# Will this change to a Trainium2 kernel pass its check?

The kernel runs 3 model parts in a row (pythia, gemma, granited) on the 8 cores of one Trainium2 chip. It is written with Tile and Bass and kept as a source tree under src/, which a build step joins into one file. The check builds it, runs it in the instruction-level simulator with the race detector on, and compares the outputs with a reference. The source before the change passes.

## The change

~~~diff
--- a/src/common/plan.py
+++ b/src/common/plan.py
@@ -64,8 +64,9 @@
     "granited: kv_raw kv s0 small s1 s2 s3 s4 s5 s6 const recv act xm gain recv2 xt",
     "gemma: down1 hid3 wo zr out mine tok first xs x1,"
     "granited: kv_raw kv s0 small s1 s2 s3 s4 s5 s6 s7 const recv act xm gain recv2 xt",
-    "gemma: out tok first xs x1, granited: kv_raw kv s0 small s1 s2 s3 s4 s5 s6 s7 s8 s9 rows s10 s11 s12 s13 s14 const"
+    "gemma: out mine tok first xs x1, granited: kv_raw kv s0 small s1 s2 s3 s4 s5 s6 s7 s8 s9 s10 s12 s13 s14 const"
     " recv act xm gain recv2 xt, shared: shared",
+    "granited: kv_raw kv s0 small s1 s2 s3 s4 s5 s6 s7 s8 s9 rows s10 s11 s12 s13 s14 const recv act xm gain recv2 xt",
 )
 BANKS = {
     "pythia": {
@@ -76,10 +77,11 @@
     "gemma": {
         "xT": (0, 1, 6), "k": (2,), "v": (3,), "rot": (7,), "q": (4, 5),
         "scores": (2, 7, 6, 6), "probs": (3, 1, 1, 1), "mix": (3, 7, 7, 7),
-        "gain": (0, 2), "warm": (4, 5, 5, 5), "row": (1,), "y": (2, 3), "mean_y": (0,), "mean_x": (6,), "x1T": (0, 7),
-        "r2": (6,), "unit": (4, 5, 2, 3), "unit_relay": (2, 3, 4, 5, 0, 1), "down": (6, 7), "mean_z": (0,),
+        "gain": (0, 2), "warm": (4, 5, 5, 5), "row": (*9 * (1,), 0, 0, 0), "y": (2, 3), "mean_y": (0,), "mean_x": (6,), "x1T": (0, 7),
+        "r2": (6,), "unit": (4, 5, 2, 3), "unit_relay": (2, 3, 4, 5, 0, 1), "mean_z": (4,),
+        "down": (6, 7, 6, 7, 5, 0, 5, 0),
     },
-    "granited": {"s": (6,), "kt": (5, 0), "mm": (1, 2, 3), "small": (4,)},
+    "granited": {"s": (6,), "kt": (5, 0, 5, 0, 6, 7, 6, 7, 5, 0, 5, 0), "mm": (1, 2, 3), "small": (4,)},
 }
 def check():
     for line in LIVE:
--- a/src/gemma/down.py
+++ b/src/gemma/down.py
@@ -1,48 +1,43 @@
 from src.common.base import ALU, F32, P
 from src.common.exchange import open_block, row_halves
 from src.common.handover import store
-from src.common.matmul import accumulate
+from src.common.matmul import accumulating
 from src.common.vector import add_scaled, times
 from src.gemma.config import COLS, D, NG, NT
 from src.gemma.consts import row_gain
 from src.gemma.oproj import my_share, scale, share
 from src.gemma.plan import allocate_down
+NEXT = 32
+STEP = 6
 ORDER = [(r, g, j) for some in (range(3), (3,)) for g in range(NG) for r in some for j in range(3)]
 def partial(k, t, half):
-    z = k.bank("down", [P, COLS])
-    accumulate(k.nc, z[:], [(k.hid[t, g][:, r, j, :], k.w_down[9 * r + 3 * g + j][half]) for r, g, j in ORDER])
-    return z
+    return [(k.hid[t, g][:, r, j, :], k.w_down[9 * r + 3 * g + j][half]) for r, g, j in ORDER]
 def product(k, t):
     nc, send, z = k.nc, k.z_send[t % 2], k.zg[t % 2]
-    nc.scalar.copy(send[:], partial(k, t, 0)[:])
+    steps = range(STEP - 1, len(ORDER), STEP)
+    ps = k.bank("down", [P, COLS])
+    yield from accumulating(nc, ps[:], partial(k, t, 0), steps)
+    nc.scalar.copy(send[:], ps[:])
     k.ex_out.to_mate(lambda rank: k.z_recv[t][:], lambda rank: send[:], k.z_recv[t])
-    nc.vector.tensor_tensor(out=z[:], in0=partial(k, t, 1)[:], in1=k.z_recv[t][:], op=ALU.add)
+    ps = k.bank("down", [P, COLS])
+    yield from accumulating(nc, ps[:], partial(k, t, 1), steps)
+    nc.vector.tensor_tensor(out=z[:], in0=ps[:], in1=k.z_recv[t][:], op=ALU.add)
     my_share(k, t, "z", z[:])
-    k.last_part = times(nc, z[:], z[:], k.g_m2[:])
+    times(nc, z[:], z[:], k.g_m2[:])
 def finish(k, t):
     add_scaled(k.nc, k.out_mine[t][:], k.zg[t % 2][:], scale(k, t, "z"), k.x1[:, t, :])
-    rows = k.out_rows[t]
-    if t:
-        k.ex_out.root(rows, k.out_mine[t][:], lambda rank: rows[:, rank, :])
-    else:
-        k.ex_out.all_gather(row_halves(lambda rank, part: rows[part, rank, :], k.out_mine[t]), rows, 32)
+    rows, mine, n = k.out_rows[t], k.out_mine[t], 0 if t else NEXT
+    if n:
+        k.ex_out.all_gather(row_halves(lambda rank, part: rows[part, rank, :], mine[0:n]), rows[0:n], n // 2)
+    k.ex_out.root(rows[n:P], mine[n:P], lambda rank: rows[n:P, rank, :])
 def store_tile(k, t):
     store(k, k.nc.sync, slice(P * t, P * t + P), slice(0, D), k.out_rows[t][:].rearrange("p r c -> p (r c)"))
 def next_rows(k):
-    return k.out_rows[0][0:32].rearrange("p r c -> p (r c)")[:, 0:2048]
-def down(k):
+    return k.out_rows[0][0:NEXT].rearrange("p r c -> p (r c)")[:, 0:2048]
+def begin(k):
     k.map.free("xs")
     k.g_m2 = row_gain(k, k.map.tile("xs", "g_m2", [P, COLS], F32), 1)
     allocate_down(k)
-    k.ex_out = open_block(k, "gemma_out", [k.rows["z"], *k.z_recv, *k.out_rows], 3 * NT, 6)
-    for t in range(NT):
-        product(k, t)
-        share(k, t, "z")
-        if t:
-            finish(k, t - 1)
-        else:
-            k.ex_hid.settle()
-        yield
-def finish_last(k):
-    finish(k, NT - 1)
+    k.ex_out = open_block(k, "gemma_out", [k.rows["z"], *k.z_recv, *k.out_rows], 3 * NT + 1, 6)
+    return [product(k, t) for t in range(NT)]
 
--- a/src/granited/attention.py
+++ b/src/granited/attention.py
@@ -37,11 +37,10 @@
                 out = ps[32 * j : 32 * j + 32, c, 0:129]
                 blockwise(k.nc, out, qx[rows, lo : lo + 32], kt[rows, b, 0:129], i == 0, i == 7)
     return ps
-def projections(k, l, xt, gain, wkv, beside_norm):
+def projections(k, l, xt, gain, wkv):
     v, s, c = k.nc.vector, k.nc.scalar, k.const
     g = gram(k, xt)
     xg, parts = scaled_input(k, xt, gain, g, BATCH)
-    wkv = beside_norm() or wkv
     (wq,) = of(k, l, "wq")
     ps, ms = qkv_matmuls(k, xg, wq, wkv, lambda: mean_square(k, parts, c["ones"][:]))
     r = rstd(k, ms)
@@ -88,11 +87,12 @@
                     first, last = (cc, h, i) == (0, 0, 0), (cc, h, i) == (1, 1, 3)
                     blockwise(k.nc, mix[32 * j : 32 * j + 32, :], probs, values, first, last)
     return mix
-def attention(k, l, xt, gain, wkv, beside_norm=lambda: None):
+def attention(k, l, xt, gain, wkv):
     v, s, t = k.nc.vector, k.nc.scalar, k.nc.tensor
-    qkv, r = projections(k, l, xt, gain, wkv, beside_norm)
+    qkv, r = projections(k, l, xt, gain, wkv)
     s_ps = scores(k)
     vx = new_values(k, qkv, r)
+    behind(k, l, "scores")
     bias, sums, pn, tot, rinv, pr = (small(k, name, 1) for name in ("bias", "sums", "pn", "tot", "rinv", "pr"))
     row_shift(k.nc, bias[:], s_ps[:, :, 0:129])
     p = act(k, "p", [128, 2, 128])
@@ -116,6 +116,5 @@
     k.loads.advance(gate)
     mg = k.recv["mg", l % 2]
     k.ex.all_gather(lambda rank: [(mg[64 * g0 : 64 * g0 + 64, rank, :], send[:, g0, :]) for g0 in range(2)], mg, 32)
-    behind(k, l, "mix")
     return mg
 
--- a/src/granited/layers.py
+++ b/src/granited/layers.py
@@ -9,37 +9,34 @@
 from src.granited.keys import BLOCKS, join_kv, key_blocks
 from src.granited.mlp import down, mlp
 from src.granited.residual import add_and_gather, finish, open_output, project_out, transpose_own
-def constants(k):
+def prepare(k):
     build_early(k)
     build_patterns(k)
     zero_backgrounds(k)
-def prepare(k):
-    constants(k)
     k.gains = transpose_rows(k, k.gain_rows[:], "const", "gains")
+    build_rotations(k)
+    build_late(k)
     yield
     key_blocks(k, 0, BLOCKS[:2])
-    yield
     key_blocks(k, 0, BLOCKS[2:])
+    k.loads.advance()
+    k.wkv = join_kv(k, 0)
 def take_input(k, x):
-    own_columns(k, k.own[:], x, OWN)
-    k.xt = transpose_rows(k, x, "xt", "xt_in")
     k.gain_a = gain_tile(k, "g_a", 0)
-def first_attention(k):
     k.ex = open_block(k, "granited", list(k.recv.values()), 4 * LAYERS - 1, 2)
     k.nc.scalar.preload_act_table(ACTF.Sqrt)
-    def beside_norm():
-        wkv = join_kv(k, 0)
-        build_rotations(k)
-        return wkv
-    mg = attention(k, 0, k.xt, k.gain_a, None, beside_norm)
+    k.xt = transpose_rows(k, x, "xt", "xt_in")
+    own_columns(k, k.own[:], x, OWN)
+def first_layer(k):
+    mg = attention(k, 0, k.xt, k.gain_a, k.wkv)
     k.xr = transpose_own(k)
-    build_late(k)
-    return mg
+    behind_attention(k, 0, mg)
 def layer(k, l):
     gain = gain_tile(k, "g_a", l)
     wkv = join_kv(k, l)
     behind_attention(k, l, attention(k, l, k.xt, gain, wkv))
 def behind_attention(k, l, mg):
+    behind(k, l, "mix")
     gain = gain_tile(k, "g_m", l)
     ps = project_out(k, l, mg)
     k.xr = add_and_gather(k, ps, k.xr, k.recv["xm", l % 2])
@@ -47,12 +44,14 @@
     if l == LAYERS - 1:
         open_output(k)
     hg = mlp(k, l, k.recv["xm", l % 2], gain)
+    behind(k, l, "hid")
     if l + 1 < LAYERS:
         key_blocks(k, l + 1, BLOCKS[:2])
     ps = down(k, l, hg)
     if l + 1 < LAYERS:
         k.xt = k.recv["xa", l % 2]
         k.xr = add_and_gather(k, ps, k.xr, k.xt)
+        behind(k, l, "out")
         key_blocks(k, l + 1, BLOCKS[2:])
     else:
         finish(k, ps, k.xr)
--- a/src/granited/loads.py
+++ b/src/granited/loads.py
@@ -2,7 +2,7 @@
 from src.common.stream import Batches, Load, whole
 from src.granited.config import E, HID, KCH, LAYERS, OWN
 from src.granited.plan import place
-PLAN = (2, 3, 3, 0, 1, 0, 1, 1, 2, 3, 3, 3, 3, 3, 3, 2)
+PLAN = (2, 3, 3, 1, 1, 1, 2, 5, 2, 3, 3, 3, 2, 2)
 def tile(k, name, layer, shape):
     region = place(name, layer)
     k.map.free(region)
--- a/src/granited/plan.py
+++ b/src/granited/plan.py
@@ -6,7 +6,7 @@
 SLOTS = (
     (0, 1, 2, 3, 4, 5, 6, 0, 1, 2),
     (3, 7, 4, 5, 6, 0, 1, 2, 8, 9),
-    (10, 11, 12, 13, 14, 3, 7, 4, 5, 6),
+    (10, 12, 13, 14, 11, 3, 7, 4, 5, 6),
 )
 def place(name, layer):
     return f"s{SLOTS[layer][UNITS.index(name)]}"
--- a/src/schedule.py
+++ b/src/schedule.py
@@ -2,15 +2,16 @@
 from src.common.relay import Relay
 from src.gemma import loads as gemma_loads
 from src.gemma import plan as gemma_plan
-from src.gemma.down import down, finish_last, next_rows, store_tile
+from src.gemma.down import begin as down_begin, finish, next_rows, store_tile
 from src.gemma.gate_up import later_groups
 from src.gemma.heads import first_pair, first_tile, fold_gains, k_and_v, open_kv, second_pair
 from src.gemma.middle import first_group, late_attention
+from src.gemma.oproj import share
 from src.granited import loads as granited_loads
 from src.granited import plan as granited_plan
 from src.granited.config import LAYERS
 from src.granited.consts import load_small
-from src.granited.layers import behind_attention, first_attention, layer, prepare, take_input
+from src.granited.layers import first_layer, layer, prepare, take_input
 from src.pythia import loads as pythia_loads
 from src.pythia import plan as pythia_plan
 from src.pythia.down import down as pythia_down
@@ -57,25 +58,29 @@
     load_small(k)
     k.loads.advance()
     later_groups(g, k.loads.advance)
-    tiles, steps = down(g), prepare(k)
-    run(tiles, 1)
-    k.loads.advance(g.last_part)
+    k.loads.advance()
+    (p0, p1, p2, p3), steps = down_begin(g), prepare(k)
+    run(p0)
+    g.ex_hid.settle()
     run(steps, 1)
-    run(tiles, 1)
-    run(steps, 1)
-    k.loads.advance(g.last_part)
-    store_tile(g, 0)
-    run(tiles, 1)
+    run(p1, 2)
+    share(g, 0, "z")
+    run(p1, 4)
     run(steps)
-    k.loads.advance(g.last_part)
-    store_tile(g, 1)
-    run(tiles)
-    k.loads.advance(g.last_part)
+    finish(g, 0)
+    run(p1)
     take_input(k, next_rows(g))
-    k.behind_send[0, "mix"] = [lambda: finish_last(g)]
-    k.behind_send[0, "x"], k.behind_send[1, "mix"] = [lambda: store_tile(g, 2)], [lambda: store_tile(g, 3)]
-    behind_attention(k, 0, first_attention(k))
-    g.ex_out.settle()
+    k.behind_send = {
+        (0, "scores"): [lambda: share(g, 1, "z"), lambda: run(p2, 1)],
+        (0, "mix"): [lambda: run(p2, 4), lambda: finish(g, 1), lambda: run(p2, 1), lambda: store_tile(g, 0)],
+        (0, "x"): [lambda: run(p2)],
+        (0, "hid"): [lambda: run(p3, 1), lambda: share(g, 2, "z"), lambda: run(p3, 5), lambda: store_tile(g, 1)],
+        (0, "out"): [lambda: run(p3, 4), lambda: finish(g, 2), lambda: run(p3), k.loads.advance],
+        (1, "scores"): [lambda: share(g, 3, "z")],
+        (1, "mix"): [lambda: finish(g, 3), lambda: store_tile(g, 2)],
+        (1, "hid"): [lambda: store_tile(g, 3), g.ex_out.settle],
+    }
+    first_layer(k)
     return k
 def schedule(program, ins, outs):
     p = pythia_stages(program, ins["pythia"], outs[0])
~~~

## Review

The change moves parts of the gemma down projection behind granited steps and alters memory lines, banks and load batches. What do the LIVE lines, sizes and bank rules in src/common/plan.py say before the change?

~~~text
$ cat -n src/common/plan.py | sed -n '1,80p'
1	SBUF_BYTES = 212480
2	ALIGN = 32
3	def stack(at, **sizes):
4	    out = {}
5	    for name, size in sizes.items():
6	        assert size % ALIGN == 0, (name, size)
7	        out[name] = (at, size)
8	        at += size
9	    assert at <= SBUF_BYTES, (out, at)
10	    return out
11	REGIONS = {
12	    "shared": stack(210688, shared=1792),
13	    "pythia": {
14	        **stack(0, wup=51200, hmT=20480, head=89600),
15	        **stack(161280, att=28960, hid=10240, mix=3072, early=4480, late=2656),
16	        **stack(0, res=10560, part0=5120),
17	        **stack(16384, y=20480),
18	        **stack(64512, part1=5120, spare=4096),
19	        **stack(94720, dn=66560, recv=20480, sum=7680),
20	    },
21	    "gemma": {
22	        **stack(36864, w_qkv=18432, xT0=9216, xT1=9216, wo=9216, wr=9216, w0=24576, qkv=18432, mixT=16384, q=8192),
23	        **stack(184320, low=5920, att=12384),
24	        **stack(159744, h2=18432, yg=4608),
25	        **stack(0, w1=24576),
26	        **stack(135168, w2=24576),
27	        **stack(36864, hid0=9216, hid1=9216, hid2=9216, hid3=9216),
28	        **stack(190240, x1T=4096, mlp=8288, tok=928, first=2176, xs=2304, x1=2656),
29	        **stack(24576, down1=12288),
30	        **stack(159744, out=18432),
31	        **stack(82944, mine=9216),
32	        **stack(112896, zr=3840),
33	    },
34	    "granited": {
35	        **stack(116736, kv_raw=4096, kv=4096, s0=8192, small=2048),
36	        **stack(0, s1=8192, s2=8192, s3=8192),
37	        **stack(135168, s4=8192, s5=8192, s6=8192),
38	        **stack(36864, act=6144, xm=2048),
39	        **stack(46080, gain=2048, recv2=3968, xt=1024),
40	        **stack(55296, s7=8192),
41	        **stack(64512, s8=8192),
42	        **stack(24576, s9=8192, rows=4096),
43	        **stack(73728, s10=8192, s11=8192),
44	        **stack(92160, s12=8192, s13=8192, s14=8192),
45	        **stack(178176, recv=6144, const=18304),
46	        **stack(184320, gain_rows=4096),
47	    },
48	}
49	LIVE = (
50	    "pythia: wup hmT head att hid mix early late",
51	    "pythia: wup hmT dn att hid mix early late",
52	    "pythia: res part0 y part1 spare dn recv sum hid mix late, gemma: w_qkv wo wr first",
53	    "pythia: res part0 y part1 spare recv sum late, gemma: w_qkv first xT0 wo wr w0 qkv mixT q att xs",
54	    "pythia: y, gemma: w_qkv first xT0 xT1 h2 wo wr w0 qkv mixT q low att xs",
55	    "gemma: w_qkv first xT1 h2 yg wo wr w0 qkv mixT q low att tok xs x1",
56	    "gemma: w1 hid0 hid1 hid2 hid3 h2 yg wo wr w0 mixT low x1T mlp tok first xs x1",
57	    "gemma: w1 down1 hid0 hid1 hid2 hid3 h2 wo wr w0 w2 low x1T mlp tok first xs x1, granited: kv_raw kv s0 small,"
58	    "shared: shared",
59	    "gemma: down1 hid0 hid1 hid2 hid3 wo w0 out mine tok first xs x1,"
60	    "granited: kv_raw kv s0 small s1 s2 s3 s4 s5 s6 const recv",
61	    "gemma: down1 hid1 hid2 hid3 wo zr out mine tok first xs x1,"
62	    "granited: kv_raw kv s0 small s1 s2 s3 s4 s5 s6 const recv act xm",
63	    "gemma: down1 hid2 hid3 wo zr out mine tok first xs x1,"
64	    "granited: kv_raw kv s0 small s1 s2 s3 s4 s5 s6 const recv act xm gain recv2 xt",
65	    "gemma: down1 hid3 wo zr out mine tok first xs x1,"
66	    "granited: kv_raw kv s0 small s1 s2 s3 s4 s5 s6 s7 const recv act xm gain recv2 xt",
67	    "gemma: out tok first xs x1, granited: kv_raw kv s0 small s1 s2 s3 s4 s5 s6 s7 s8 s9 rows s10 s11 s12 s13 s14 const"
68	    " recv act xm gain recv2 xt, shared: shared",
69	)
70	BANKS = {
71	    "pythia": {
72	        "warm": (3,), "ga": (6,), "rot": (2,), "norm": (4, 5, 6, 7), "norm3": (6, 7, 6), "qkv": (0, 1, 2, 3, 4, 5),
73	        "qkt": (0, 1, 5, 6), "scores": (2,), "probs": (3,), "values": (7,), "mix": (6,), "bup": (6,),
74	        "up": (4, 5, 0, 1), "down": (0, 1, 2, 3), "sums": (4, 5),
75	    },
76	    "gemma": {
77	        "xT": (0, 1, 6), "k": (2,), "v": (3,), "rot": (7,), "q": (4, 5),
78	        "scores": (2, 7, 6, 6), "probs": (3, 1, 1, 1), "mix": (3, 7, 7, 7),
79	        "gain": (0, 2), "warm": (4, 5, 5, 5), "row": (1,), "y": (2, 3), "mean_y": (0,), "mean_x": (6,), "x1T": (0, 7),
80	        "r2": (6,), "unit": (4, 5, 2, 3), "unit_relay": (2, 3, 4, 5, 0, 1), "down": (6, 7), "mean_z": (0,),
~~~

The regions place zr at 112896 for 3840 bytes and s14 from 108544 to 116736, and mine at 82944 overlaps s11 at 81920. Where do z_send, z_recv, zg, out_mine and out_rows lie?

~~~text
$ cat -n src/gemma/plan.py | sed -n '76,110p'
76	def allocate_hidden(k, tiles):
77	    for t in tiles:
78	        for g in range(NG):
79	            k.hid[t, g] = k.map.tile(f"hid{t}", f"hid{t}{g}", [P, N_CORES // 2, 3, P])
80	def allocate_down(k):
81	    m = k.map
82	    k.out_rows = m.tiles("out", "out_rows", NT, [P, N_CORES, COLS])
83	    k.out_mine = m.tiles("mine", "out_mine", NT, [P, COLS])
84	    k.zg, k.z_send = (m.tiles("mine", name, 2, [P, COLS], F32) for name in ("zg", "z_send"))
85	    k.z_recv = [*m.tiles("zr", "z_recv", NT - 1, [P, COLS], F32), m.tile("xs", "z_recv_last", [P, COLS], F32)]
86	    k.row["z"], k.rows["z"] = m.tile("mine", "row_z", [P, P], F32), m.tile("mine", "rows_z", [P, P], F32)
~~~

The new PLAN has 14 entries against 16: which loads, and in which order, does granited/loads.py issue?

~~~text
$ cat -n src/granited/loads.py | sed -n '1,70p'
1	from functools import partial
2	from src.common.stream import Batches, Load, whole
3	from src.granited.config import E, HID, KCH, LAYERS, OWN
4	from src.granited.plan import place
5	PLAN = (2, 3, 3, 0, 1, 0, 1, 1, 2, 3, 3, 3, 3, 3, 3, 2)
6	def tile(k, name, layer, shape):
7	    region = place(name, layer)
8	    k.map.free(region)
9	    out = k.streamed[name, layer] = k.map.tile(region, f"{name}_{layer}", [128] + shape)
10	    return out
11	def of(k, layer, *names):
12	    return [k.streamed[name, layer] for name in names]
13	def rows(k, name, l):
14	    return k.ins[name][l].rearrange("(p c) n -> p c n", c=KCH)
15	def wq(k, l):
16	    return [whole(tile(k, "wq", l, [KCH, 256]), rows(k, "w_q", l))]
17	def wkv(k, l):
18	    for name in ("wk", "wv"):
19	        k.streamed[name, l] = k.map.turn("kv_raw", name, [128, KCH, E], n=1)
20	    return [whole(k.streamed[name, l], rows(k, "w_" + name[1], l)) for name in ("wk", "wv")]
21	def kc(k, l):
22	    src = k.ins["k_past"][l].rearrange("b o (q s) e -> (b o q) s e", q=4)
23	    out = tile(k, "kc", l, [64 * E])
24	    return [Load([out], [(out[:].rearrange("p (s e) -> p s e", e=E), src)])]
25	def vc(k, l):
26	    src = k.ins["v_past"][l].rearrange("(b1 b2) o (p c) e -> (b2 o p) b1 (c e)", b2=2, c=4)
27	    return [whole(tile(k, "vc", l, [16, 4 * E]), src)]
28	def wo(k, l):
29	    return [whole(tile(k, "wo", l, [KCH, OWN]), k.ins["w_o"][l].rearrange("(c p) n -> p c n", p=128))]
30	def wgu(k, l, quarter):
31	    out, chunks = tile(k, f"wgu{quarter}", l, [2, 4, HID]), slice(4 * quarter, 4 * quarter + 4)
32	    return [Load([out], [(out[:, i], rows(k, name, l)[:, chunks, :]) for i, name in enumerate(("w_gate", "w_up"))])]
33	def wd(k, l, a):
34	    src = k.ins["w_down"][l].rearrange("(a p c) n -> a p c n", a=2, c=KCH)
35	    return [whole(tile(k, f"wd{a}", l, [KCH, OWN]), src[a])]
36	def batches(k):
37	    units = [partial(kc, k, 0)]
38	    for l in range(LAYERS):
39	        units += [partial(load, k, l) for load in (wkv, wq, vc, wo)]
40	        units += [partial(wgu, k, l, quarter) for quarter in range(4)]
41	        units += [partial(wd, k, l, a) for a in range(2)]
42	        units += [partial(kc, k, l + 1)] * (l + 1 < LAYERS)
43	    return Batches(k.stream, "granited", units, PLAN)
~~~

Both PLAN lists sum to 33 units; units run kc0, then wkv, wq, vc, wo, four wgu, two wd, next kc. What is UNITS, so which unit takes which slot, and where do the other granited tiles lie?

~~~text
$ cat -n src/granited/plan.py | sed -n '1,80p'
1	from src.common.arena import Map
2	from src.common.base import F32
3	from src.common.layer import Layer
4	from src.granited.config import BATCH, D, KCH, KT_PITCH, LAYERS, OWN
5	UNITS = ("kc", "wq", "vc", "wo", "wgu0", "wgu1", "wgu2", "wgu3", "wd0", "wd1")
6	SLOTS = (
7	    (0, 1, 2, 3, 4, 5, 6, 0, 1, 2),
8	    (3, 7, 4, 5, 6, 0, 1, 2, 8, 9),
9	    (10, 11, 12, 13, 14, 3, 7, 4, 5, 6),
10	)
11	def place(name, layer):
12	    return f"s{SLOTS[layer][UNITS.index(name)]}"
13	def begin(program, ins, out):
14	    k = Layer(program, Map(program.arena, "granited"), ins, out)
15	    m, c, k.streamed, k.behind_send = k.map, {}, {}, {}
16	    k.gain_rows = m.tile("gain_rows", "gain_rows", [2 * LAYERS, D])
17	    for name, shape in (
18	        ("kt", [BATCH, KT_PITCH]), ("angles", [2, 32]), ("mask", [BATCH]), ("ones", [128]),
19	        ("rot_q0", [128]), ("rot_q1", [128]), ("rot_k", [128]),
20	        ("qx", [BATCH * 32 + 32]), ("ptx", [4, 16 * 32 + 32]), ("keep", [2, 64]),
21	        ("swap", [2, 2, 32]), ("full", [128]), ("rep_m", [4, BATCH]),
22	    ):
23	        c[name] = m.tile("const", name, [128] + shape)
24	    c["wide"], c["one"] = m.tile("const", "wide", [1, 2, 4, 32]), m.tile("const", "one", [1, 1])
25	    c["cs"] = m.tile("const", "cos_sin", [128, 2], F32)
26	    k.own = m.tile("const", "x_own", [BATCH, OWN])
27	    k.const = c
28	    k.recv = {}
29	    for name, region, shape in (
30	        ("mg", "recv", [8, 2 * BATCH]), ("xm", "xm", [KCH, BATCH]), ("hg", "recv", [2, KCH * BATCH]),
31	        ("xa", "recv2", [KCH, BATCH]),
32	    ):
33	        for l in range(2):
34	            k.recv[name, l] = m.tile(region, f"{name}_{l}", [128] + shape)
35	    return k
~~~

Slots: layer 1 uses s3, s7, s4 to s6, s0 to s2, s8, s9, layer 2 s10 to s14, then s3, s7 and s4 to s6. The calls of advance decide which batch meets which gate: where do they and behind stand in granited/attention.py?

~~~text
$ cat -n src/granited/attention.py | sed -n '1,80p'
1	from src.common.base import ACTF, ALU, BF16, F32
2	from src.common.matmul import accumulate, blockwise
3	from src.common.order import apart
4	from src.common.softmax import exp_rows, row_shift
5	from src.common.vector import add_scaled
6	from src.granited.config import BATCH, E, GRP, KCH
7	from src.granited.loads import of
8	from src.granited.norm import gram, mean_square, rstd, scaled_input, small
9	def behind(k, l, what):
10	    for step in k.behind_send.get((l, what), ()):
11	        step()
12	def act(k, name, shape, dtype=BF16):
13	    return k.map.turn("act", name, shape, dtype, n=1)
14	def qkv_matmuls(k, xg, wq, wkv, between):
15	    ps = k.bank("mm", [128, 3, BATCH])
16	    for c in range(KCH):
17	        for j in range(2):
18	            w = wq[:, c, 128 * j : 128 * j + 128]
19	            blockwise(k.nc, ps[:, j, :], w, xg[:, c, :], c == 0 and j == 0, c == KCH - 1)
20	    mid = between()
21	    accumulate(k.nc, ps[:, 2, :], [(wkv[:, c, :], xg[:, c, :]) for c in range(KCH)], first=False, skip_group_check=True)
22	    return ps, mid
23	def rotate(k, qkv):
24	    ps = k.bank("mm", [128, GRP, BATCH])
25	    ps_k = k.bank("small", [128, BATCH])
26	    for g in range(GRP):
27	        blockwise(k.nc, ps[:, g, :], k.const[f"rot_q{g % 2}"][:], qkv[:, g // 2, :], g == 0, True)
28	    k.last_rotated = accumulate(k.nc, ps_k[:], [(k.const["rot_k"][:], qkv[:, 2, :])])
29	    return ps, ps_k
30	def scores(k):
31	    qx, kt, ps = k.const["qx"], k.const["kt"], k.bank("s", [128, 2, 512])
32	    for i in range(8):
33	        for j in range(4):
34	            for c in range(2):
35	                b, rows = 8 * j + i, slice(64 * c, 64 * c + 64)
36	                lo = 32 * b - 4 * i
37	                out = ps[32 * j : 32 * j + 32, c, 0:129]
38	                blockwise(k.nc, out, qx[rows, lo : lo + 32], kt[rows, b, 0:129], i == 0, i == 7)
39	    return ps
40	def projections(k, l, xt, gain, wkv, beside_norm):
41	    v, s, c = k.nc.vector, k.nc.scalar, k.const
42	    g = gram(k, xt)
43	    xg, parts = scaled_input(k, xt, gain, g, BATCH)
44	    wkv = beside_norm() or wkv
45	    (wq,) = of(k, l, "wq")
46	    ps, ms = qkv_matmuls(k, xg, wq, wkv, lambda: mean_square(k, parts, c["ones"][:]))
47	    r = rstd(k, ms)
48	    qkv = act(k, "qkv", [128, 3, BATCH])
49	    s.copy(qkv[:], ps[:])
50	    s.preload_act_table(ACTF.Exp)
51	    rot, rot_k = rotate(k, qkv)
52	    if l == 0:
53	        k.loads.advance(k.last_rotated)
54	    v.tensor_mul(
55	        c["qx"][:, 0 : 32 * BATCH].rearrange("p (b f) -> p b f", f=32)[:, :, 0:GRP],
56	        rot[:].rearrange("p g b -> p b g"), r[:].unsqueeze(2).to_broadcast([128, BATCH, GRP]),
57	    )
58	    v.tensor_mul(c["kt"][:, :, 128:129], rot_k[:].unsqueeze(2), r[:].unsqueeze(2))
59	    return qkv, r
60	def new_values(k, qkv, r):
61	    vrep = act(k, "vrep", [128, BATCH, GRP])
62	    spread = lambda t: t.unsqueeze(2).to_broadcast([64, BATCH, GRP])
63	    k.nc.gpsimd.tensor_mul(vrep[64:128], spread(qkv[64:128, 2, :]), spread(r[64:128, :]))
64	    vx = k.bank("small", [128, E], BF16)
65	    k.nc.tensor.transpose(vx[:], vrep[64:128].rearrange("p b g -> p (b g)"), k.consts.ident[64:128, 64:128])
66	    return vx
67	def spread_probs(k, p):
68	    v, s, t, ident, ptx = k.nc.vector, k.nc.scalar, k.nc.tensor, k.consts.ident, k.const["ptx"]
69	    blocks = ptx[:, :, 0 : 16 * 32].rearrange("p a (b f) -> p a b f", f=32)
70	    for cc in range(2):
71	        pt = k.bank("mm", [128, 2, 128], BF16)
72	        for h in range(2):
73	            for b2 in range(2):
74	                t.transpose(pt[64 * b2 : 64 * b2 + 64, h, :], p[:, cc, 64 * h : 64 * h + 64], ident[:])
75	        src = pt[:].rearrange("p h (b x g) -> p h b x g", x=2, g=GRP)
76	        even = v.tensor_copy(blocks[0:64, 2 * cc : 2 * cc + 2, :, 0:4], src[0:64, :, :, 0])
77	        odd = s.copy(blocks[64:128, 2 * cc : 2 * cc + 2, :, 4:8], src[64:128, :, :, 1])
78	        apart(k.tc, odd, even, "one PSUM bank, but different quadrants")
79	def value_matmuls(k, vc):
80	    ptx, mix = k.const["ptx"], k.bank("mm", [128, E])
~~~

The exchange steps are moved too: how are share, scale and my_share built in gemma/oproj.py, and which bank and tiles do they use?

~~~text
$ cat -n src/gemma/oproj.py | sed -n '1,80p'
1	from src.common.base import P
2	from src.common.matmul import accumulating, transposed
3	from src.common.norms import gain, rstd_pow, square_sum
4	from src.common.vector import add_scaled, times
5	from src.gemma.config import COLS, EPS, ROOT_D
6	MEANS = "yxz"
7	def my_share(k, t, n, values):
8	    i = MEANS.index(n)
9	    square_sum(k.nc, values, k.junk[:, 0 : values.shape[1]], ROOT_D, k.tok[t]["mine"][:, i : i + 1])
10	def share(k, t, n):
11	    nc, i = k.nc, MEANS.index(n)
12	    ps = k.bank("row", [1, P])
13	    nc.tensor.matmul(ps[:], k.tok[t]["mine"][:, i : i + 1], k.consts.ident32[:], start=True, stop=True)
14	    row = k.row[n][32 * t : 32 * t + 1, :]
15	    nc.scalar.copy(row, ps[:])
16	    block = k.ex_out if n == "z" else k.ex_mix
17	    block.everyone(k.rows[n][32 * t : 32 * t + 8, :], row, "R p q -> S (R p) q")
18	def output_projection(k, t):
19	    y = k.bank("y", [P, COLS])
20	    yield from accumulating(k.nc, y[:], [(k.mixT[t][:, i // 2, i % 2, :], k.wo[:, i, :]) for i in range(16)], (7,))
21	    my_share(k, t, "y", y[:])
22	    times(k.nc, k.yg[t][:], y[:], k.g_a2[:])
23	def scale(k, t, n):
24	    nc, eight = k.nc, slice(32 * t, 32 * t + 8)
25	    ps = k.bank("mean_" + n, [P, 1])
26	    nc.tensor.matmul(ps[:], k.rows[n][eight, :], k.consts.ones32[eight, 0:1], start=True, stop=True)
27	    r = k.tok[t]["r"][:, 2 * MEANS.index(n) : 2 * MEANS.index(n) + 2]
28	    nc.vector.tensor_scalar_add(r[:, 0:1], ps[:], EPS)
29	    rstd_pow(k, r[:, 1:2], r[:, 0:1])
30	    return r[:, 1:2]
31	def residual(k, t):
32	    r = scale(k, t, "y")
33	    add_scaled(k.nc, k.x1[:, t, :], k.yg[t][:], r, k.xs[:, t, :])
34	    my_share(k, t, "x", k.x1[:, t, :])
35	def mlp_input(k, t):
36	    nc = k.nc
37	    main = k.x1[:, t, 0:256].rearrange("p (m j) -> p j m", j=2)
38	    rest = k.x1[:, t, 256:288].rearrange("p (m j) -> p j m", j=2)
39	    ps = transposed(k, "x1T", [P, 2, P], [main[:, j, :] for j in range(2)])
40	    ps_rest = transposed(k, "x1T", [16, 2, P], [rest[:, j, :] for j in range(2)])
41	    a, b = k.x1T[t]
42	    for j in range(2):
43	        gain(nc, "dve", a[:, j, :], ps[:, j, :], k.gm[:, j : j + 1])
44	    k.ex_h.everyone(k.h_main[t][:].rearrange("p (R j) q -> p R j q", j=2), a[:], "R p j q -> S p R j q")
45	    for j in range(2):
46	        k.last_x1T = nc.vector.tensor_scalar_mul(b[:, j, :], ps_rest[:, j, :], k.gr[:, j : j + 1])
47	    k.ex_h.everyone(k.h_rest[t][:], b[:], "R i j q -> S (R i) j q")
48	def mlp_scale(k, t):
49	    r = scale(k, t, "x")
50	    yield
51	    gain(k.nc, "dve", k.diag[:], k.consts.ident32[:], r)
52	    yield
53	    ps = k.bank("r2", [P, P])
54	    k.nc.tensor.matmul(ps[:], k.consts.ones32[:], k.diag[:], start=True, stop=True)
55	    k.nc.vector.tensor_copy(k.r2[:, t, :], ps[:])
~~~

The open block has a tile list, a count 3 * NT + 1 and a 6: what do open_block, to_mate and settle do with them?

~~~text
$ cat -n src/common/exchange.py | sed -n '1,80p'
1	import concourse.bass as bass
2	from src.common.base import GROUP, N_CORES
3	from src.common.routes import BY_XOR, TO_ROOT, arms, engines, route
4	RING = 59
5	class Exchange:
6	    def __init__(self, tc):
7	        self.tc, self.blocks = tc, []
8	def open_block(k, name, outs, arrivals, lanes):
9	    blocks = k.exchange.blocks
10	    blocks.append(Block(k.exchange.tc, name, outs, arrivals, lanes, first=not blocks))
11	    return blocks[-1]
12	class Block:
13	    def __init__(self, tc, name, outs, arrivals, lanes, first):
14	        self.tc = tc
15	        n = RING if first else arrivals + lanes
16	        self.block = tc.collective(replica_groups=GROUP, shared_outs=[o[:] for o in outs], sems=n, stream=name)
17	        self.cc = self.block.__enter__()
18	        slots = list(self.cc.sems)[n - arrivals - lanes :]
19	        self.arrivals, self.lanes = slots[:arrivals], slots[arrivals:]
20	        self.unread = []
21	        self.expected = {}
22	    def arrival(self):
23	        sem = self.arrivals.pop(0)
24	        self.expected[id(sem)] = 0
25	        return sem
26	    def landed(self, sem, acquire):
27	        return self.cc.wait_inc(sem, self.expected.pop(id(sem)), acquire=[a[:] for a in acquire])
28	    def _lane(self):
29	        lane = self.lanes.pop(0)
30	        self.lanes.append(lane)
31	        while any(u[0] is lane for u in self.unread):
32	            self.settle_oldest()
33	        return lane
34	    def settle_oldest(self):
35	        lane = self.unread[0][0]
36	        mine = [u for u in self.unread if u[0] is lane]
37	        self.unread = [u for u in self.unread if u[0] is not lane]
38	        count = sum(u[1] for u in mine)
39	        sources = [source for u in mine for source in u[2]]
40	        self.cc.wait_inc(lane, count, acquire_for_writing=sources, block_collective=True)
41	    def settle(self, keep=0):
42	        while len(self.unread) > keep:
43	            self.settle_oldest()
44	    def release(self, tile):
45	        while any(source.tensor.name == tile[:].tensor.name for u in self.unread for source in u[2]):
46	            self.settle_oldest()
47	    def _sent(self, lane, count, sources):
48	        if self.block is not None:
49	            self.block.__exit__(None, None, None)
50	            self.block = None
51	        self.unread.append((lane, count, sources))
52	    def broadcast(self, dst, src, to=None, **pattern):
53	        arrived, lane = to or self.arrivals.pop(0), self._lane()
54	        inc = self.cc.remote_dma_broadcast_einops(dst, src, remote_sem=arrived, local_sem=lane, **pattern)
55	        self._sent(lane, self.tc.nc.gpsimd.remote_dma_broadcast_local_sem_inc, [src])
56	        if to is None:
57	            self.cc.wait_inc(arrived, inc, acquire=[dst])
58	        else:
59	            self.expected[id(to)] += inc
60	    def everyone(self, dst, src, pattern):
61	        self.broadcast(dst, src, repeat=pattern)
62	    def direct(self, sends, landing, packets=None):
63	        arrived, lane = self.arrivals.pop(0), self._lane()
64	        due, sent = [], set()
65	        for rank, chip in arms(self.tc):
66	            due = due or arriving(sends, chip)
67	            mine = [(route(chip[rank], chip[to], mask), chip[to], dst, src) for to, mask, dst, src in sends(rank, chip)]
68	            self.cc.remote_dma_fused([transfer(*one, arrived, packets) for one in mine], local_sem=lane)
69	            sent.add(sum(engines(mask) for mask, *_ in mine))
70	            if len(set(due)) > 1 and due[rank]:
71	                self.cc.wait_inc(arrived, due[rank], acquire=[landing[:]])
72	        (count,) = sent
73	        self._sent(lane, count, [src for *_, src in mine])
74	        if len(set(due)) == 1:
75	            self.cc.wait_inc(arrived, due[0], acquire=[landing[:]])
76	    def to_mate(self, dst, src, landing):
77	        self.direct(lambda rank, chip: [(rank ^ 1, None, dst(rank), src(rank))], landing)
78	    def pair(self, slots, src, landing):
79	        two = lambda rank: ((rank ^ 1, 0x00FF), (rank, 0xFF00))
80	        self.direct(lambda rank, chip: [(to, mask, slots[rank & 1], src) for to, mask in two(rank)], landing)
~~~

The layer calls behind at more places: what stood in granited/layers.py before the change, and where does behind stand there?

~~~text
$ cat -n src/granited/layers.py | sed -n '1,75p'
1	from src.common.base import ACTF
2	from src.common.exchange import open_block
3	from src.common.handover import own_columns
4	from src.granited.attention import attention, behind
5	from src.granited.config import LAYERS, OWN
6	from src.granited.consts import (
7	    build_early, build_late, build_patterns, build_rotations, gain_tile, transpose_rows, zero_backgrounds,
8	)
9	from src.granited.keys import BLOCKS, join_kv, key_blocks
10	from src.granited.mlp import down, mlp
11	from src.granited.residual import add_and_gather, finish, open_output, project_out, transpose_own
12	def constants(k):
13	    build_early(k)
14	    build_patterns(k)
15	    zero_backgrounds(k)
16	def prepare(k):
17	    constants(k)
18	    k.gains = transpose_rows(k, k.gain_rows[:], "const", "gains")
19	    yield
20	    key_blocks(k, 0, BLOCKS[:2])
21	    yield
22	    key_blocks(k, 0, BLOCKS[2:])
23	def take_input(k, x):
24	    own_columns(k, k.own[:], x, OWN)
25	    k.xt = transpose_rows(k, x, "xt", "xt_in")
26	    k.gain_a = gain_tile(k, "g_a", 0)
27	def first_attention(k):
28	    k.ex = open_block(k, "granited", list(k.recv.values()), 4 * LAYERS - 1, 2)
29	    k.nc.scalar.preload_act_table(ACTF.Sqrt)
30	    def beside_norm():
31	        wkv = join_kv(k, 0)
32	        build_rotations(k)
33	        return wkv
34	    mg = attention(k, 0, k.xt, k.gain_a, None, beside_norm)
35	    k.xr = transpose_own(k)
36	    build_late(k)
37	    return mg
38	def layer(k, l):
39	    gain = gain_tile(k, "g_a", l)
40	    wkv = join_kv(k, l)
41	    behind_attention(k, l, attention(k, l, k.xt, gain, wkv))
42	def behind_attention(k, l, mg):
43	    gain = gain_tile(k, "g_m", l)
44	    ps = project_out(k, l, mg)
45	    k.xr = add_and_gather(k, ps, k.xr, k.recv["xm", l % 2])
46	    behind(k, l, "x")
47	    if l == LAYERS - 1:
48	        open_output(k)
49	    hg = mlp(k, l, k.recv["xm", l % 2], gain)
50	    if l + 1 < LAYERS:
51	        key_blocks(k, l + 1, BLOCKS[:2])
52	    ps = down(k, l, hg)
53	    if l + 1 < LAYERS:
54	        k.xt = k.recv["xa", l % 2]
55	        k.xr = add_and_gather(k, ps, k.xr, k.xt)
56	        key_blocks(k, l + 1, BLOCKS[2:])
57	    else:
58	        finish(k, ps, k.xr)
~~~

The w_down tiles are read by p2 and p3, which now run inside layer 0 of granited: in which regions does gemma/loads.py place them?

~~~text
$ cat -n src/gemma/loads.py | sed -n '1,80p'
1	from functools import partial
2	from concourse import bass
3	from src.common.base import N_CORES, P
4	from src.common.stream import Batches, Load, in_steps, whole
5	from src.gemma.config import COLS
6	def projections(k):
7	    rows = lambda name: k.ins[name].rearrange("(p k) c -> p k c", p=P)
8	    k_and_v = [in_steps(k.wk, rows("w_k"), 6), in_steps(k.wv, rows("w_v"), 6)]
9	    return [whole(k.ga_raw, k.ins["g_a"].rearrange("(p k) -> p k", p=P)), *k_and_v, in_steps(k.wq, rows("w_q"), 6)]
10	def tables(k):
11	    parts = [(k.rot_raw[:, i, :, :], k.ins[n].rearrange("(t p) e -> p t e", p=P)) for i, n in enumerate(("cos", "sin"))]
12	    return [Load([k.rot_raw], parts)]
13	def small_gains(k):
14	    rows = [(k.g2_raw[:, i, :], k.ins[n].rearrange("(o c) -> o c", o=1)) for i, n in enumerate(("g_a2", "g_m2"))]
15	    main, rest = k.ins["g_m"][0:256], k.ins["g_m"][256:288]
16	    return [
17	        Load([k.g2_raw], rows),
18	        whole(k.gm_raw, main.rearrange("(p j) -> p j", j=2)),
19	        whole(k.gr_raw, rest.rearrange("(i j) -> i j", j=2)),
20	    ]
21	def output_weights(k):
22	    return [in_steps(k.wo, k.ins["w_o"].rearrange("(k p) c -> p k c", p=P), 2)]
23	def rest(k, name):
24	    w, pieces = k.w_rest[name], []
25	    for r in range(N_CORES):
26	        rows = k.ins[name][COLS * r + 256 : COLS * (r + 1), :].rearrange("(i j) c -> i j c", j=2)
27	        pieces.append((w[16 * r : 16 * r + 16, :, :], rows))
28	    return [Load([w], pieces)]
29	def main_rows(k, name, g, step):
30	    if (name, g) not in k.w_all:
31	        k.w_all[name, g] = k.map.tile(f"w{g}", f"{name}{g}", [P, 16, 384])
32	    w, cols = k.w_all[name, g], slice(384 * g, 384 * (g + 1))
33	    dst = w[:].rearrange("p (R j) c -> p R j c", j=2)
34	    src = k.ins[name].rearrange("(R q) c -> R q c", q=COLS)[:, 0:256, cols].rearrange("R (p j) c -> p R j c", j=2)
35	    pieces = [(r, j) for r in range(0, N_CORES, step) for j in range(2)]
36	    return [Load([w], [(dst[:, r : r + step, j, :], src[:, r : r + step, j, :]) for r, j in pieces])]
37	def down(k, region, count):
38	    k.map.free(region)
39	    rows, loads = k.ins["w_down"].rearrange("(n i p) c -> n p i c", p=P, i=2), []
40	    own = (k.rank(k.nc.sync) & 1) * COLS
41	    for _ in range(count):
42	        n = len(k.w_down) // 2
43	        w = k.map.tile(region, f"w_down{n}", [P, 2, 2, COLS])
44	        k.w_down += [(w[:, 0, i, :], w[:, 1, i, :]) for i in range(2)]
45	        loads.append(Load([w], [(w[:, h], rows[n][:, :, bass.ds(at, COLS)]) for h, at in enumerate((COLS - own, own))]))
46	    return loads
47	def batches(k):
48	    gate_up = lambda g, step: [partial(main_rows, k, name, g, step) for name in ("w_gate", "w_up")]
49	    first = [partial(projections, k), partial(small_gains, k), partial(output_weights, k)]
50	    first += [partial(rest, k, "w_gate"), partial(rest, k, "w_up")]
51	    units = [partial(tables, k), *gate_up(0, 2), *gate_up(1, 8), *gate_up(2, 8)]
52	    units += [partial(down, k, *place) for place in (("wo", 4), ("down1", 5), ("w0", 9))]
53	    return Batches(k.stream, "gemma", first + units, (5, 1, 2, 2, 4, 1))
~~~

The mlp of granited calls its own bank and advance: which banks and load gates stand in granited/mlp.py?

~~~text
$ cat -n src/granited/mlp.py | sed -n '1,80p'
1	from src.common.base import ACTF, ALU, BF16, F32
2	from src.common.exchange import row_halves
3	from src.common.matmul import blockwise
4	from src.granited.attention import act
5	from src.granited.config import BATCH, KCH, LAYERS
6	from src.granited.loads import of
7	from src.granited.norm import gram, mean_square, rstd, scaled_input, small
8	def gate_up(k, xg, wgu, between):
9	    ps = k.bank("mm", [128, 2, 128])
10	    for c in range(KCH):
11	        for q in range(4):
12	            w = wgu[c // 4][:, :, c % 4, q::4]
13	            blockwise(k.nc, ps[32 * q : 32 * q + 32], xg[:, c, :], w, c == 0, c == KCH - 1)
14	        if c == 7:
15	            mid = between()
16	    return ps, mid
17	def mlp(k, l, xt, gain):
18	    v, s, t = k.nc.vector, k.nc.scalar, k.nc.tensor
19	    g = gram(k, xt)
20	    xg, parts = scaled_input(k, xt, gain, g, 1)
21	    spread = k.const["rep_m"][:].rearrange("p q b -> p (q b)")
22	    gu, ms = gate_up(k, xg, of(k, l, "wgu0", "wgu1", "wgu2", "wgu3"), lambda: mean_square(k, parts, spread))
23	    r = rstd(k, ms)
24	    s.preload_act_table(ACTF.Tanh)
25	    hr = small(k, "hr", 1)
26	    v.tensor_scalar_mul(hr[:], r[:], 0.5)
27	    hz, th, zu = (act(k, name, [128, 128], F32) for name in ("hz", "th", "zu"))
28	    v.tensor_scalar(out=hz[:], in0=gu[:, 0, :], scalar1=hr[:], scalar2=None, op0=ALU.mult)
29	    s.activation(th[:], hz[:], ACTF.Tanh)
30	    v.scalar_tensor_tensor(out=zu[:], in0=gu[:, 1, :], scalar=r[:], in1=hz[:], op0=ALU.mult, op1=ALU.mult)
31	    s.preload_act_table(ACTF.Sqrt)
32	    hid = act(k, "hid", [128, 128])
33	    v.scalar_tensor_tensor(out=hid[:], in0=th[:], scalar=1.0, in1=zu[:], op0=ALU.add, op1=ALU.mult)
34	    ht = k.bank("mm", [128, 128], BF16)
35	    gate = t.transpose(ht[:], hid[:], k.consts.ident[:])
36	    k.loads.advance(gate)
37	    send = k.map.turn("act", "h_send", [128, 128])
38	    v.tensor_copy(send[:], ht[:])
39	    hg = k.recv["hg", l % 2]
40	    at = lambda rank, row: 32 * (rank % 4) + row // 4
41	    place = lambda rank, rows: hg[at(rank, rows.start) : at(rank, rows.stop), rank // 4, :]
42	    k.ex.all_gather(row_halves(place, send), hg, 32)
43	    return hg
44	def down(k, l, hg):
45	    ps = k.bank("mm", [128, 2, BATCH])
46	    for a, wd in enumerate(of(k, l, "wd0", "wd1")):
47	        for ch in range(KCH):
48	            for part in range(2):
49	                w, x = wd[:, ch, part::2], hg[:, a, BATCH * ch : BATCH * ch + BATCH]
50	                last = blockwise(k.nc, ps[:, part, :], w, x, (a, ch, part) == (0, 0, 0), (a, ch) == (1, KCH - 1))
51	    if l + 1 < LAYERS:
52	        k.loads.advance(last)
53	    return ps
~~~

The banks of kt now run over twelve entries: how many kt banks does each key_blocks draw?

~~~text
$ cat -n src/granited/keys.py | sed -n '1,70p'
1	from src.common.base import BF16
2	from src.common.matmul import copy, transposes
3	from src.common.relay import bank_pipeline
4	from src.granited.config import E, KCH
5	from src.granited.loads import of
6	BLOCKS = ((0, 0), (0, 1), (1, 0), (1, 1))
7	ENGINES = ("dve", "act")
8	def key_blocks(k, layer, blocks):
9	    nc, kt, ident = k.nc, k.const["kt"], k.consts.ident
10	    (kc,) = of(k, layer, "kc")
11	    banks = [k.bank("kt", [128, 8, 128], BF16) for _ in range(min(2, len(blocks)))]
12	    def fill(ps, t, h):
13	        at = [128 * (2 * (8 * t + j) + h) for j in range(8)]
14	        return transposes(nc, [ps[:, j, :] for j in range(8)], [kc[:, a : a + 128] for a in at], ident[:])
15	    def empty(ps, t, h):
16	        dst = kt[:, :, 64 * h : 64 * h + 64].rearrange("p b (q u) -> p b q u", q=4)[:, :, :, 8 * t : 8 * t + 8]
17	        return copy(nc, ENGINES[h], dst, ps[:].rearrange("p u (b q) -> p b q u", q=4))
18	    steps = []
19	    for n, (t, h) in enumerate(blocks):
20	        last = all(other != h for _, other in blocks[n + 1 :])
21	        steps.append((
22	            lambda ps, t=t, h=h: fill(ps, t, h), ENGINES[h], lambda ps, t=t, h=h: empty(ps, t, h), [kt] * last,
23	        ))
24	    bank_pipeline(k.keys_relay, "key_blocks", steps, banks, [kc, ident])
25	def join_kv(k, layer):
26	    wk, wv = of(k, layer, "wk", "wv")
27	    t = k.map.turn("kv", "wkv", [128, KCH, 2 * E], n=1)
28	    k.nc.scalar.copy(t[:, :, 0:E], wk[:])
29	    k.nc.gpsimd.tensor_copy(t[:, :, E:], wv[:])
30	    return t
~~~

In slots and banks the lines agree: wd0_1 reaches s8 and wd1_1 s9 after p3 is emitted. What do all_gather, root and row_halves do with slices, arrivals and lanes?

~~~text
$ cat -n src/common/exchange.py | sed -n '80,150p'
80	        self.direct(lambda rank, chip: [(to, mask, slots[rank & 1], src) for to, mask in two(rank)], landing)
81	    def to_half(self, halves, landing, packets, turn):
82	        def sends(rank, chip):
83	            some = range(rank // 4, N_CORES, 2)
84	            pairs = [(to, BY_XOR[chip[to].pnc ^ chip[rank].pnc ^ turn & 1]) for to in some]
85	            return [(to, 1 << e, *half) for to, two in pairs for e, half in zip(two, halves(rank))]
86	        self.direct(sends, landing, packets)
87	    def root(self, dst, src, slot):
88	        n = src.shape[0] // 8
89	        def sends(rank, chip):
90	            mask = [e for e in range(16) if TO_ROOT[rank // 4] >> e & 1]
91	            return [(0, 1 << e, slot(rank)[n * i : n * i + n], src[n * i : n * i + n]) for i, e in enumerate(mask)]
92	        self.direct(sends, dst, n)
93	    def all_to_all(self, halves, landing, packets):
94	        def sends(rank, chip):
95	            pairs = [(to, BY_XOR[chip[to].pnc ^ chip[rank].pnc]) for to in range(N_CORES)]
96	            return [(to, 1 << e, *half) for to, two in pairs for e, half in zip(two, halves(rank, to))]
97	        self.direct(sends, landing, packets)
98	    def all_gather(self, halves, landing, packets):
99	        self.all_to_all(lambda rank, to: halves(rank), landing, packets)
100	def arriving(sends, chip):
101	    due = [0] * N_CORES
102	    for sender in range(N_CORES):
103	        for to, mask, *_ in sends(sender, chip):
104	            due[to] += engines(route(chip[sender], chip[to], mask))
105	    return due
106	def transfer(mask, to, dst, src, arrived, packets):
107	    there = bass.Dst(dst, rid=to.rid, pnc=to.pnc, write_sem=arrived.sem)
108	    if packets is None:
109	        return bass.RemoteDMATransfer(dma_engine_mask=mask, srcs=[src], dsts=[there])
110	    form = bass.DmaForm("packet", rows=packets)
111	    return bass.RemoteDMATransfer(dma_engine_mask=mask, pieces=[([bass.Src(src)], [there])], forms=[form])
112	def row_halves(place, src):
113	    n = src.shape[0] // 2
114	    return lambda rank: [(place(rank, rows), src[rows]) for rows in (slice(0, n), slice(n, 2 * n))]
~~~

Memory and banks close on the lines read. Does the changed kernel pass the check?

## Verdict

1. The change spreads gemma tiles 2 and 3 of down over granited layers 0 and 1 and shifts banks and load batches.
2. Memory: PLAN still sums to 33 units. s7 lies over hid2, and s8, s9 and s10 over hid3, down1 and wo; p2 ends at (0, x) and p3 at (0, out). s14 lies over zr and s11 over mine. No slot is reloaded ahead of its emitted reader.
3. Banks: The down tiles of p1 take 6 and 7, the layer 0 keys 5 and 0. s holds two banks, 6 and 7, while p2 opens 5. Layer 1 keys take 6 and 7, the down tiles of p3 5 and 0. Row 0 and mean_z 4 fall between their users.
4. z_send and zg: finish(g, t-2) still precedes the copy and the product of tile t; it reads the mate's share, sent after the mate's add.
5. Arrivals: 4 mate, 4 share and 5 finish sends make 13, equal to 3 * NT + 1.
6. Open: ex_out sends at (0, scores) inside the open granited block, and rows 32 to 128 are sent in smaller packets. Both are weighed as likely harmless.

Forecast: passes.

## The check

~~~text
tile_stack_pythia_gemma_granited.py: 50 modules, 2521 lines
Relative error of output 0 in the simulator: 3.905e-03
Relative error of output 1 in the simulator: 6.814e-03
Relative error of output 2 in the simulator: 7.996e-03
1 passed
~~~

## What the pass rests on

The changed kernel passed all three outputs; the run does not show why. The kt banks 6 and 7 for layer 1 keep clear of bank 5, which p3 fills by the end of (0, hid) and copies out at (0, out). What does Tile do when a tile overlaps one that is used again later?

~~~text
$ grep -rnE 'offset=|last use|released? (when|after|once)|deadlock|tile slot' docs/trainium-docs/programming-models/02-tile.md
(library or docs, not printed)
~~~

How do the BANKS lines of the changed src/common/plan.py now stand?

~~~text
$ cat -n src/common/plan.py | sed -n '70,90p'
70	)
71	BANKS = {
72	    "pythia": {
73	        "warm": (3,), "ga": (6,), "rot": (2,), "norm": (4, 5, 6, 7), "norm3": (6, 7, 6), "qkv": (0, 1, 2, 3, 4, 5),
74	        "qkt": (0, 1, 5, 6), "scores": (2,), "probs": (3,), "values": (7,), "mix": (6,), "bup": (6,),
75	        "up": (4, 5, 0, 1), "down": (0, 1, 2, 3), "sums": (4, 5),
76	    },
77	    "gemma": {
78	        "xT": (0, 1, 6), "k": (2,), "v": (3,), "rot": (7,), "q": (4, 5),
79	        "scores": (2, 7, 6, 6), "probs": (3, 1, 1, 1), "mix": (3, 7, 7, 7),
80	        "gain": (0, 2), "warm": (4, 5, 5, 5), "row": (*9 * (1,), 0, 0, 0), "y": (2, 3), "mean_y": (0,), "mean_x": (6,), "x1T": (0, 7),
81	        "r2": (6,), "unit": (4, 5, 2, 3), "unit_relay": (2, 3, 4, 5, 0, 1), "mean_z": (4,),
82	        "down": (6, 7, 6, 7, 5, 0, 5, 0),
83	    },
84	    "granited": {"s": (6,), "kt": (5, 0, 5, 0, 6, 7, 6, 7, 5, 0, 5, 0), "mm": (1, 2, 3), "small": (4,)},
85	}
86	def check():
87	    for line in LIVE:
88	        used = []
89	        for part in line.split(","):
90	            layer, names = part.strip().split(":")
~~~

Line 48 of 02-tile.md says that tiles placed with offset= may overlap, and that Tile holds back the first write of such a tile until earlier tiles sharing those bytes have been used for the last time. The plan lines stand as in the diff. What does the build say if layer 1 keys take banks 5 and 0?

At (0, hid) the first half of gemma tile 3 fills down bank 5: run(p3, 1) and run(p3, 5) issue its 36 matmuls, but the scalar copy that last reads it comes at (0, out). In between, behind_attention calls key_blocks for layer 1, which takes banks 6 and 7. Back on 5 and 0, its transposes wait for that copy. The copy comes behind the first key_blocks call of layer 1 and down in program order, so Tile's scheduler should find a cycle of waits at the build.

~~~diff
--- a/src/common/plan.py
+++ b/src/common/plan.py
@@ -81,7 +81,7 @@
         "r2": (6,), "unit": (4, 5, 2, 3), "unit_relay": (2, 3, 4, 5, 0, 1), "mean_z": (4,),
         "down": (6, 7, 6, 7, 5, 0, 5, 0),
     },
-    "granited": {"s": (6,), "kt": (5, 0, 5, 0, 6, 7, 6, 7, 5, 0, 5, 0), "mm": (1, 2, 3), "small": (4,)},
+    "granited": {"s": (6,), "kt": (5, 0), "mm": (1, 2, 3), "small": (4,)},
 }
 def check():
     for line in LIVE:
~~~

Deadlock at the build is likely: the scheduler should report that the layer 1 key_blocks tile waits for the slot of bank 5, held by the down tile of p3 whose copy stands behind it. No core should run.

~~~text
tile_stack_pythia_gemma_granited.py: 50 modules, 2521 lines
E   concourse.bass_interp.DeadlockException: Deadlock detected!
E   Tile wgu2_1_14210 (needed by I-17612, InstRemoteWaitInc from src/common/stream.py:26) is waiting for a slot of tag 'offset=0 bytes=8192 bufs=1 align_bytes=32' of pool 'sbuf' (bufs=1); all of that tag's slots are held by wd0_0_12944.
E   Tile kt_221_14118 (needed by I-17600, InstRemoteWaitInc from src/common/relay.py:11) is waiting for a slot of tag 'offset=10240 bytes=2048 bufs=1 align_bytes=32' of pool 'psum' (bufs=1); all of that tag's slots are held by down_219_14074.
E   If the tiles on a line above must be live at the same time, raise bufs= for their tag or give some of them another tag.
E   If tiles on the same bytes must be live at the same time, give one of them other bytes, for example with offset= or a larger ring window.
Core 0 deadlocked waiting for tile slot wgu2_1_14210 (space=SB, bytes=1048576, tag=Some("offset=0 bytes=8192 bufs=1 align_bytes=32_sbuf_95")) in I-17612
Core 0 deadlocked waiting for tile slot kt_221_14118 (space=PSUM, bytes=262144, tag=Some("offset=10240 bytes=2048 bufs=1 align_bytes=32_psum_98")) in I-17600
(cores stuck: [0]; every core's waits and its program are in check.log)
1 failed
~~~

## Why

In src/common/plan.py the changed kernel gives layer 1's kt tiles banks 6 and 7. At (0, "hid") the matmuls of gemma tile 3's first half fill a down tile in bank 5; the scalar copy that reads it is issued at (0, "out"), and the first key_blocks call of layer 1 comes between. With only the kt banks set back to (5, 0), the build ended in a scheduler deadlock: kt_221 waited for the slot at offset 10240, bank 5, held by down_219. The runs do not isolate the load batches, the ex_out sends or the other bank changes. In these runs the kernel passed where key blocks took banks with no down tile still to be copied out, and failed where they took the bank of one whose copy was issued later.

Read before the verdict: src/common/plan.py:1-80, src/gemma/plan.py:76-110, src/granited/loads.py:1-70, src/granited/plan.py:1-80, src/granited/attention.py:1-80, src/gemma/oproj.py:1-80, src/common/exchange.py:1-80, src/granited/layers.py:1-75, src/gemma/loads.py:1-80, src/granited/mlp.py:1-80, src/granited/keys.py:1-70, src/common/exchange.py:80-150.
